# Will this change to a Trainium2 kernel pass its check?

The kernel runs 3 model parts in a row (switch, bloom560, glmedge) on the 8 cores of one Trainium2 chip. It is written with Tile and Bass and kept as a source tree under src/, which a build step joins into one file. The check builds it, runs it in the instruction-level simulator with the race detector on, and compares the outputs with a reference. The source before the change passes.

## The change

~~~diff
--- a/src/bloom560/sections.py
+++ b/src/bloom560/sections.py
@@ -32,11 +32,11 @@
         biases = prepare.biases(k)
         warm(k, 3, 9)
         after(k, k.nc.sync, "zall2_1")
-        load.load_up(k, (6,))
+        load.load_up(k, (3, 4, 5, 6))
         k.dve.wait(k.nc.sync, biases)
         load.load_up(k, (2, 7))
         load.load_row_biases(k)
-        load.load_down(k, range(4))
+        load.load_down(k, range(3))
         attention.attention(k, biases)
 def feed(k):
     nc = k.nc
@@ -52,7 +52,7 @@
         warm(k, 2, 7)
         arrived, *ticks = outproj.project(k)
         k.pe.wait(nc.sync, arrived)
-        late = load.load_down(k, range(4, 8))
+        late = load.load_down(k, range(3, 8))
         k.pe.wait(nc.sync, ticks[1])
         loaded = glm_load.load_gate_up(k) | {"g": gain}
         ready = outproj.norm(k, ticks)
--- a/src/switch/attention.py
+++ b/src/switch/attention.py
@@ -4,29 +4,28 @@
 class Attention(Units):
     units = [(0, i, 1024) for i in range(8)] + [(1, i, 1024) for i in range(4)]
     on_dve = (1, 3, 5, 7, 9)
-    def __init__(self, k, tokens, keys, queries, first_v, ones):
+    def __init__(self, k, tokens, keys, queries, ones):
         super().__init__(k)
         a = k.a
         self.key, self.v = a.k1, a.v1
         self.s, self.p, self.pt, self.nat, self.negm, self.rec, self.back = a.s1, a.p1, a.pt1, a.nat1, a.negm1, a.rec1, a.flip
         self.tokens, self.ones, self.ready = tokens, ones, {0: [*keys, queries]}
-        self.v0 = qkv.values(k, 0, first_v, ones)
-    def second_q(self):
-        self.q1 = qkv.project(self.k, qkv.Q, 1, self.tokens)
+    def first_v(self):
+        self.v0 = qkv.values(self.k, 0, qkv.project_v(self.k, 0, self.tokens, range(3, 4)), self.ones)
+    def second(self):
+        k = self.k
+        k.act.wait(k.nc.tensor, self.v0)
+        self.q1 = qkv.project(k, qkv.Q, 1, self.tokens)
+        self.ready[4] = [qkv.queries(k, 1, self.q1, on_act=True)]
     def second_v(self):
-        self.ready[4] = [qkv.queries(self.k, 1, self.q1, on_act=True)]
-        self.pv1 = qkv.project_v(self.k, 1, self.tokens, range(4))
-    def take_v(self):
         k = self.k
-        self.v1 = qkv.values(k, 1, self.pv1, self.ones)
+        self.v1 = qkv.values(k, 1, qkv.project_v(k, 1, self.tokens, range(4)), self.ones)
         k.act.wait(k.nc.vector, self.ready[4][0][1])
         self.qb = qkv.query_b(k, self.q1)
         self.ready[8] = [(k.dve, self.qb)]
     def score(self, u):
         for counter, tick in self.ready.get(u, ()):
             counter.wait(self.k.nc.tensor, tick)
-        if u == 0:
-            self.k.act.wait(self.k.nc.tensor, self.v0)
         super().score(u)
     def turn(self, u):
         if u == 1:
@@ -49,5 +48,5 @@
         out = mix[0:64, :, 64 * g : 64 * g + 64] if g < 2 else mix[64:128, :, bass.ds(self.k.half * 64, 64)]
         return out.rearrange("p s (b j) -> p b s j", b=2), turned.rearrange("p (b s j) -> p b s j", b=2, s=8)
     def run(self):
-        super().run({0: self.second_q, 1: self.second_v, 2: self.take_v})
+        super().run({0: self.first_v, 1: self.second, 2: self.second_v})
 
--- a/src/switch/outproj.py
+++ b/src/switch/outproj.py
@@ -13,8 +13,7 @@
     for lo, hi in WIDE:
         for r in range(8):
             last = nc.tensor.matmul(a.ps[:, lo:hi], a.got1[:, r, :], a.wo1[:, r, lo:hi], start=False, stop=r == 7)
-            if r == 7 or not ticks:
-                ticks.append(k.pe(last))
+        ticks.append(k.pe(last))
     return ticks
 def select(k, ticks):
     nc, a, pe, act, dve = k.nc, k.a, k.pe, k.act, k.dve
--- a/src/switch/plan.py
+++ b/src/switch/plan.py
@@ -9,7 +9,8 @@
     **stack(WU2 + 28_672, ("xo", [768], BF)),
     **stack(WU2 + 30_720, ("bias_a", [1920], BF), ("bias_b", [1408], BF), end=N0),
     **stack(A0, ("x1all", [8, 768], BF), ("h1t", [6, 1024], BF)),
-    **stack(A0, ("s1", [2, 1024], F32), ("p1", [2, 1024], BF), ("pt1", [2, 1024], BF), ("nat1", [4, 64], BF)),
+    **stack(A0, ("s1", [2, 1024], F32), ("p1", [2, 1024], BF), ("nat1", [4, 64], BF)),
+    **stack(WU2 + 24_576, ("pt1", [2, 1024], BF)),
     **stack(A0 + 24_576, ("qa1", [1024], BF), ("k1", [1024], BF), ("v1", [8, 2, 65], BF), ("qb1", [512], BF), ("mix1", [8, 128], BF), ("got1", [8, 128], BF)),
     **stack(
         A0 + 35_872,
--- a/src/switch/qkv.py
+++ b/src/switch/qkv.py
@@ -32,19 +32,20 @@
     a, v = k.a, k.nc.vector
     k.pe.wait(v, projected)
     return k.dve(v.tensor_scalar_mul(tiles(a.qb1[:], back=True), natural(a.ps[:, bass.ds(k.half * 512 + 3072, 512)]), a.sides[:, 1:2]))
+VALUES = (7, 5)
 def project_v(k, n, tokens, parts):
     nc, a = k.nc, k.a
     for i in parts:
         at = 512 * n + 128 * i
         for t in range(KT):
             tokens.wait(nc.tensor, "out", n, t)
-            last = nc.tensor.matmul(a.bank(1 + 4 * n)[:, 128 * i : 128 * i + 128], a.h1t[:, t, at : at + 128], heads(k, V, t), start=t == 0, stop=t == KT - 1)
+            last = nc.tensor.matmul(a.bank(VALUES[n])[:, 128 * i : 128 * i + 128], a.h1t[:, t, at : at + 128], heads(k, V, t), start=t == 0, stop=t == KT - 1)
     return k.pe(last)
 def values(k, n, projected, ones):
     a, s = k.a, k.nc.scalar
     k.pe.wait(s, projected)
     k.pool.wait(s, ones)
-    v = a.bank(1 + 4 * n).rearrange("p (i c) -> p i c", i=4)
+    v = a.bank(VALUES[n]).rearrange("p (i c) -> p i c", i=4)
     for head, at in ((0, k.half_s * 64), (1, 64 - k.half_s * 64)):
         last = s.copy(a.v1[:, 4 * n : 4 * n + 4, head, 0:64], v[:, :, bass.ds(at, 64)])
     return k.act(last)
--- a/src/switch/sections.py
+++ b/src/switch/sections.py
@@ -22,9 +22,9 @@
         left_out = prepare.zero(k)
         got_x = front.load_x(k, 0)
         got_c = columns.direct(k, a.ga1, "switch_g_a", 6)
-        got_w = qkv.load_w(k, (qkv.K, qkv.Q))
+        got_w = qkv.load_w(k, (qkv.K,))
         got_x |= front.load_x(k, 1)
-        got_w |= qkv.load_w(k, (qkv.V,))
+        got_w |= qkv.load_w(k, (qkv.Q, qkv.V))
         k.find_index()
         got_b = load.load_bias(k)
         load.load_out_projection(k)
@@ -51,16 +51,20 @@
             x.scale(i)
             if i % 2:
                 x.turn(i // 2)
+        x.square(4)
         k.dve.wait(nc.vector, gain)
-        for b in range(3):
-            x.out(0, b)
-        landed(nc.tensor, *got_w.values())
+        x.out(0, 1)
+        x.square(5)
+        x.rstd(2)
+        x.out(0, 0)
+        x.out(0, 2)
+        landed(nc.tensor, got_w[qkv.K])
         first_k = qkv.project(k, qkv.K, 0, x)
+        landed(nc.tensor, got_w[qkv.Q])
         first_q = qkv.project(k, qkv.Q, 0, x)
-        for i in range(4, 8):
-            x.square(i)
-            if i % 2:
-                x.rstd(i // 2)
+        x.square(6)
+        x.square(7)
+        x.rstd(3)
         for i in range(4, 8):
             x.scale(i)
             if i % 2:
@@ -68,9 +72,10 @@
         keys = [qkv.keys(k, 0, first_k, on_act=True)]
         for b in range(3):
             x.out(1, b)
-        first_v = qkv.project_v(k, 0, x, range(1))
+        landed(nc.tensor, got_w[qkv.V])
+        qkv.project_v(k, 0, x, range(2))
         second_k = qkv.project(k, qkv.K, 1, x)
-        first_v = qkv.project_v(k, 0, x, range(1, 4))
+        qkv.project_v(k, 0, x, range(2, 3))
         k.dve.wait(nc.scalar, sides)
         queries = qkv.queries(k, 0, first_q, on_act=True)
         keys.append(qkv.keys(k, 1, second_k, on_act=False))
@@ -78,7 +83,7 @@
             nc.vector.wait_ge(*ticket)
         k.pool.wait(nc.vector, zeros)
         k.pool.wait(nc.tensor, late)
-        attention.Attention(k, x, keys, queries, first_v, ones).run()
+        attention.Attention(k, x, keys, queries, ones).run()
         warm(k, 0, 4)
 def dispatch(k):
     a = k.a
@@ -95,9 +100,7 @@
         k.dve(k.nc.vector.tensor_copy(a.gm1f[:], a.gm1[:]))
         outproj.begin(k)
         touch(k, pe="wo1", act="sent", dve="h1", bank=6)
-        arrived, *ticks = outproj.project(k)
-        k.pe.wait(k.nc.sync, arrived)
-        bloom_load.load_up(k, (0, 1))
+        ticks = outproj.project(k)
         outproj.select(k, ticks)
         finished(k, k.act, "sent")
         finished(k, k.dve, "sent")
@@ -120,7 +123,7 @@
         k.pe.wait(nc.sync, arrived)
         got_down = load.load_expert(k, "down")
         bloom_load.load_out_projection(k)
-        bloom_load.load_up(k, (3, 4, 5))
+        bloom_load.load_up(k, (0, 1))
         aside = prepare.alongside(k)
         hid = experts.gate_up(k, ready, aside)
         for _ in aside:
~~~

## Review

The change moves pt1 in plan.py, reorders the bloom load_up calls, changes V banks to 7 and 5, and reorders attention steps. What order of instructions does src/switch/sections.py hold before the change, and which waits stand around each step?

~~~text
$ cat -n src/switch/sections.py | sed -n '1,80p'
1	from src.bloom560 import load as bloom_load
2	from src.bloom560 import prepare
3	from src.common import columns, constants
4	from src.common.norm import LN_EXP
5	from src.common.order import finished, section
6	from src.common.stream import landed
7	from src.common.warm import touch, warm
8	from src.switch import attention, experts, front, load, outproj, qkv, route
9	def attend(k):
10	    nc, a = k.nc, k.a
11	    with section(
12	        k, "switch_attention",
13	        pe="ps ident zeros x1all h1t w_raw qa1 qb1 k1 p1 pt1 v1 nat1 flip",
14	        act="ps x1all junk_s r1 ga1f h1t qa1 k1 sides v1 s1 negm1 p1 pt1",
15	        dve="ps ga1 ga1f x1all junk_v r1 h1t side sides k1 qa1 qb1 bias_a bias_b s1 negm1 pt1 rec1 nat1 mix1",
16	        pool=constants.ALL + " gx2 bx2 wext2 v1 mix1",
17	    ):
18	        nc.scalar.preload_act_table_set(LN_EXP)
19	        ident, filled, late = constants.build(k)
20	        ones = k.pool(nc.gpsimd.memset(a.v1[:, :, :, 64:65], 1.0))
21	        zeros = k.pool(nc.gpsimd.memset(a.mix1[:], 0.0))
22	        left_out = prepare.zero(k)
23	        got_x = front.load_x(k, 0)
24	        got_c = columns.direct(k, a.ga1, "switch_g_a", 6)
25	        got_w = qkv.load_w(k, (qkv.K, qkv.Q))
26	        got_x |= front.load_x(k, 1)
27	        got_w |= qkv.load_w(k, (qkv.V,))
28	        k.find_index()
29	        got_b = load.load_bias(k)
30	        load.load_out_projection(k)
31	        load.load_own_tokens(k)
32	        route.load_gates(k)
33	        columns.direct(k, a.gm1, "switch_g_m", 6)
34	        load.load_expert(k, "gate")
35	        load.load_expert(k, "up")
36	        bloom_load.load_qkv(k, left_out)
37	        bloom_load.load_vectors(k)
38	        columns.load_turned(k)
39	        x = front.Tokens(k, got_x)
40	        sides = constants.sides(k, filled)
41	        k.pool.wait(nc.tensor, filled)
42	        warm(k, 3, 7)
43	        for i in range(4):
44	            x.square(i)
45	            if i % 2:
46	                x.rstd(i // 2)
47	        nc.vector.wait_ge(*got_c)
48	        gain = k.dve(nc.vector.tensor_copy(a.ga1f[:], a.ga1[:]))
49	        k.dve.wait(nc.scalar, gain)
50	        for i in range(4):
51	            x.scale(i)
52	            if i % 2:
53	                x.turn(i // 2)
54	        k.dve.wait(nc.vector, gain)
55	        for b in range(3):
56	            x.out(0, b)
57	        landed(nc.tensor, *got_w.values())
58	        first_k = qkv.project(k, qkv.K, 0, x)
59	        first_q = qkv.project(k, qkv.Q, 0, x)
60	        for i in range(4, 8):
61	            x.square(i)
62	            if i % 2:
63	                x.rstd(i // 2)
64	        for i in range(4, 8):
65	            x.scale(i)
66	            if i % 2:
67	                x.turn(i // 2)
68	        keys = [qkv.keys(k, 0, first_k, on_act=True)]
69	        for b in range(3):
70	            x.out(1, b)
71	        first_v = qkv.project_v(k, 0, x, range(1))
72	        second_k = qkv.project(k, qkv.K, 1, x)
73	        first_v = qkv.project_v(k, 0, x, range(1, 4))
74	        k.dve.wait(nc.scalar, sides)
75	        queries = qkv.queries(k, 0, first_q, on_act=True)
76	        keys.append(qkv.keys(k, 1, second_k, on_act=False))
77	        for ticket in got_b:
78	            nc.vector.wait_ge(*ticket)
79	        k.pool.wait(nc.vector, zeros)
80	        k.pool.wait(nc.tensor, late)
~~~

The diff shows load_up and load_down lists moved between sections. What waits stand before each load in src/bloom560/sections.py, and in which section does each run?

~~~text
$ cat -n src/bloom560/sections.py | sed -n '1,71p'
1	from src.bloom560 import attention, front, load, mlp, outproj, prepare
2	from src.common.kernel import ACTF
3	from src.common.norm import LN_EXP
4	from src.common.order import finished, section
5	from src.common.warm import after, touch, warm
6	from src.glmedge import front as glm_front
7	from src.glmedge import load as glm_load
8	from src.glmedge import mlp as glm_mlp
9	from src.switch import combine
10	def begin(k):
11	    with section(
12	        k, "bloom_norm",
13	        pe="ps comb back_in ident z2 zeros",
14	        act="ps zeros y0b mv2 z2t",
15	        dve="y0b st2 mv2 z2 qa2 qb2 v2",
16	    ):
17	        touch(k, pe="comb", act="z2t", dve="y0b z2")
18	        k.act.wait(k.nc.scalar, k.act(k.nc.scalar.activation(k.a.y0b[:, 767:768], k.a.zeros[:, 0:1], ACTF.Copy)))
19	        front.norm(k, *combine.combine(k))
20	        finished(k, k.dve, "z2t", "ps")
21	        prepare.pad(k)
22	def attend(k):
23	    with section(
24	        k, "bloom_attention",
25	        pe="ps ident vrows wraw2 ba2 wext2 bx2 wqkv2 zall2_0 zall2_1 vt2 qa2 qb2 k2 p2 pt2 v2 nat2 zeros",
26	        act="ps zeros bias2 qa2 vt2 v2 s2 negm2 p2 pt2",
27	        dve="ps cols bias2 qb2 k2 alibi2 negm2 s2 pt2 rec2 nat2 mix2",
28	        pool="strip3 zall2_1 seen",
29	    ):
30	        glm_front.constants(k)
31	        touch(k, pe="wqkv2", act="qa2 vt2 v2 p2", dve="k2 qb2 s2 mix2")
32	        biases = prepare.biases(k)
33	        warm(k, 3, 9)
34	        after(k, k.nc.sync, "zall2_1")
35	        load.load_up(k, (6,))
36	        k.dve.wait(k.nc.sync, biases)
37	        load.load_up(k, (2, 7))
38	        load.load_row_biases(k)
39	        load.load_down(k, range(4))
40	        attention.attention(k, biases)
41	def feed(k):
42	    nc = k.nc
43	    with section(
44	        k, "bloom_mlp",
45	        pe="ps zeros ones brow2 ident y0b got2 wo2 z3 h3t hid2 y1b " + " ".join(f"wd2_{i}" for i in range(8)),
46	        act="ps zeros mv2 shift2 z3 h3t gm2f bm2f hid2 cols r3",
47	        dve="g3 g3f w3u",
48	    ):
49	        gain = glm_load.load_gain(k)
50	        touch(k, pe="wo2 wu2_0 wu2_3 wu2_6 wu2_2 wu2_7 wd2_0 wd2_1", act="hid2", dve="z3 h3t")
51	        outproj.begin(k)
52	        warm(k, 2, 7)
53	        arrived, *ticks = outproj.project(k)
54	        k.pe.wait(nc.sync, arrived)
55	        late = load.load_down(k, range(4, 8))
56	        k.pe.wait(nc.sync, ticks[1])
57	        loaded = glm_load.load_gate_up(k) | {"g": gain}
58	        ready = outproj.norm(k, ticks)
59	        glm_front.own_rows(k)
60	        finished(k, k.dve, "own3")
61	        gelu = mlp.up(k, ready)
62	        finished(k, k.pe, *(f"wu2_{i}" for i in range(8)))
63	        k.pe.wait(nc.sync, k.pe.n)
64	        glm_load.load_down(k)
65	        nc.scalar.preload_act_table_set(LN_EXP)
66	        glm_mlp.fold(k, loaded, "gate", range(8))
67	        done = mlp.down(k, gelu, late)
68	        warm(k, 3, 10)
69	        glm_front.scale(k, *glm_front.round_rows(k, done))
70	        finished(k, k.dve, *"ps st2 mv2 shift2 z3 h3t gm2f bm2f junk3 r3 strip3 w3g z4".split())
71	        glm_mlp.fold(k, loaded, "up", range(8))
~~~

The diff reorders first_v, second and second_v, but shows no full run loop. What does src/switch/attention.py hold for score, turn and the other hooks?

~~~text
$ cat -n src/switch/attention.py | sed -n '1,52p'
1	import concourse.bass as bass
2	from src.common.softmax import Units
3	from src.switch import qkv
4	class Attention(Units):
5	    units = [(0, i, 1024) for i in range(8)] + [(1, i, 1024) for i in range(4)]
6	    on_dve = (1, 3, 5, 7, 9)
7	    def __init__(self, k, tokens, keys, queries, first_v, ones):
8	        super().__init__(k)
9	        a = k.a
10	        self.key, self.v = a.k1, a.v1
11	        self.s, self.p, self.pt, self.nat, self.negm, self.rec, self.back = a.s1, a.p1, a.pt1, a.nat1, a.negm1, a.rec1, a.flip
12	        self.tokens, self.ones, self.ready = tokens, ones, {0: [*keys, queries]}
13	        self.v0 = qkv.values(k, 0, first_v, ones)
14	    def second_q(self):
15	        self.q1 = qkv.project(self.k, qkv.Q, 1, self.tokens)
16	    def second_v(self):
17	        self.ready[4] = [qkv.queries(self.k, 1, self.q1, on_act=True)]
18	        self.pv1 = qkv.project_v(self.k, 1, self.tokens, range(4))
19	    def take_v(self):
20	        k = self.k
21	        self.v1 = qkv.values(k, 1, self.pv1, self.ones)
22	        k.act.wait(k.nc.vector, self.ready[4][0][1])
23	        self.qb = qkv.query_b(k, self.q1)
24	        self.ready[8] = [(k.dve, self.qb)]
25	    def score(self, u):
26	        for counter, tick in self.ready.get(u, ()):
27	            counter.wait(self.k.nc.tensor, tick)
28	        if u == 0:
29	            self.k.act.wait(self.k.nc.tensor, self.v0)
30	        super().score(u)
31	    def turn(self, u):
32	        if u == 1:
33	            self.k.act.wait(self.k.nc.tensor, self.v1)
34	        super().turn(u)
35	    def mix(self, u):
36	        if u == 0:
37	            self.k.act.wait(self.k.nc.tensor, self.v1)
38	            self.k.dve.wait(self.k.nc.tensor, self.qb)
39	        super().mix(u)
40	    def q(self, head, tile):
41	        return (self.k.a.qb1 if head else self.k.a.qa1)[:, 128 * tile : 128 * tile + 128]
42	    def bias(self, head, tile, n):
43	        table, at = (self.k.a.bias_b, 128 * (3 - tile)) if head else (self.k.a.bias_a, 128 * (7 - tile))
44	        return table[:, at : at + n]
45	    def weights(self, p, j):
46	        return p[:, 512 * (j // 4) + j % 4 : 512 * (j // 4) + 512 : 4]
47	    def sent(self, g, turned):
48	        mix = self.k.a.mix1
49	        out = mix[0:64, :, 64 * g : 64 * g + 64] if g < 2 else mix[64:128, :, bass.ds(self.k.half * 64, 64)]
50	        return out.rearrange("p s (b j) -> p b s j", b=2), turned.rearrange("p (b s j) -> p b s j", b=2, s=8)
51	    def run(self):
52	        super().run({0: self.second_q, 1: self.second_v, 2: self.take_v})
~~~

The diff shows that Attention inherits from Units and passes a dictionary of steps to run. In what order does src/common/softmax.py score, exponentiate, turn and mix each unit, and with which banks and waits?

~~~text
$ cat -n src/common/softmax.py | sed -n '1,80p'
1	from src.common.arena import BF
2	from src.common.kernel import ACTF, ALU, chain
3	NARROW = ((slice(0, 65), slice(0, 64), 64), (slice(65, 130), slice(0, 64), 64))
4	WIDE = ((slice(0, 128), slice(0, 64), 64), (slice(2, 130), slice(63, 127), 127))
5	class Units:
6	    key = v = s = p = pt = nat = negm = rec = back = None
7	    units = on_dve = ()
8	    columns = NARROW
9	    def __init__(self, k):
10	        self.k, self.t = k, {}
11	    def score(self, u):
12	        k, nc, (head, tile, n) = self.k, self.k.nc, self.units[u]
13	        if u >= 2:
14	            k.dve.wait(nc.tensor, self.t["max", u - 2])
15	        out = k.a.bank(2 * (u % 2), 2)
16	        for x in range(0, n, 512):
17	            last = nc.tensor.matmul(out[:, x : min(n, x + 512)], self.q(head, tile), self.key[:, x : min(n, x + 512)], start=True, stop=True)
18	        self.t["score", u] = k.pe(last)
19	    def maximum(self, u):
20	        k, v, (head, tile, n) = self.k, self.k.nc.vector, self.units[u]
21	        k.pe.wait(v, self.t["score", u])
22	        if u >= 2:
23	            k.act.wait(v, self.t["exp", u - 2])
24	        self.t["max", u] = k.dve(v.tensor_tensor_reduce(
25	            out=self.s[:, u % 2, 0:n], in0=k.a.bank(2 * (u % 2), 2)[:, 0:n], in1=self.bias(head, tile, n), scale=-1.0, scalar=3.0e38,
26	            op0=ALU.add, op1=ALU.min, accum_out=self.negm[:, u : u + 1],
27	        ))
28	    def exp(self, u):
29	        k, s, n = self.k, self.k.nc.scalar, self.units[u][2]
30	        k.dve.wait(s, self.t["max", u])
31	        if u >= 2:
32	            k.pe.wait(s, self.t["turn", u - 2])
33	        self.t["exp", u] = k.act(s.activation(self.p[:, u % 2, 0:n], self.s[:, u % 2, 0:n], ACTF.Exp, bias=self.negm[:, u : u + 1], scale=-1.0))
34	    def turn(self, u):
35	        k, nc, n = self.k, self.k.nc, self.units[u][2]
36	        k.act.wait(nc.tensor, self.t["exp", u])
37	        if u >= 2:
38	            counter, tick = self.t["copy", u - 2]
39	            counter.wait(nc.tensor, tick)
40	        for j in range(n // 128):
41	            last = nc.tensor.transpose(k.a.bank(4 + u % 2, dtype=BF)[:, 128 * j : 128 * j + 128], self.weights(self.p[:, u % 2, :], j), k.a.ident[:])
42	        self.t["turn", u] = k.pe(last)
43	    def copy(self, u):
44	        k, nc, n = self.k, self.k.nc, self.units[u][2]
45	        eng, c, copy = (nc.vector, k.dve, nc.vector.tensor_copy) if u in self.on_dve else (nc.scalar, k.act, nc.scalar.copy)
46	        k.pe.wait(eng, self.t["turn", u])
47	        if u >= 2:
48	            k.pe.wait(eng, self.t["mix", u - 2])
49	        self.t["copy", u] = c, c(copy(self.pt[:, u % 2, 0:n], k.a.bank(4 + u % 2, dtype=BF)[:, 0:n]))
50	    def mix(self, u):
51	        k, nc, (head, _, n) = self.k, self.k.nc, self.units[u]
52	        counter, tick = self.t["copy", u]
53	        counter.wait(nc.tensor, tick)
54	        if u % 4 == 0 and u >= 8:
55	            k.dve.wait(nc.tensor, self.t["sent", u // 4 - 2])
56	        taken = self.columns[head][0]
57	        out, v = k.a.bank(6 + u // 4 % 2)[:, 128 * (u % 4) :][:, 0 : taken.stop - taken.start], self.v[:].rearrange("p j h e -> p j (h e)")
58	        self.t["mix", u] = k.pe(chain(nc, out, ((self.pt[:, u % 2, 128 * j : 128 * j + 128], v[:, j, taken]) for j in range(n // 128))))
59	    def normalize(self, g):
60	        k, v, (_, own, total) = self.k, self.k.nc.vector, self.columns[self.units[4 * g][0]]
61	        out = k.a.bank(6 + g % 2).rearrange("p (u e) -> p u e", u=4)
62	        k.pe.wait(v, self.t["mix", 4 * g + 3])
63	        k.dve.wait(v, k.dve(v.reciprocal(self.rec[:, 0:4], out[:, :, total])))
64	        self.t["nat", g] = k.dve(v.tensor_tensor(self.nat[:], out[:, :, own], self.rec[:, 0:4].unsqueeze(2).broadcast_to([128, 4, 64]), op=ALU.mult))
65	    def send(self, g):
66	        k, nc = self.k, self.k.nc
67	        k.dve.wait(nc.tensor, self.t["nat", g])
68	        turned = k.a.bank(6 + g % 2, dtype=BF)[0:64, 0:512]
69	        for u in range(4):
70	            last = nc.tensor.transpose(turned[:, 128 * u : 128 * u + 128], self.nat[:, u, :], self.back[:])
71	        k.pe.wait(nc.vector, k.pe(last))
72	        out, in_ = self.sent(g, turned)
73	        self.t["sent", g] = k.dve(nc.vector.tensor_copy(out, in_))
74	    def run(self, beside=None):
75	        n = len(self.units)
76	        for step in range(n + 5):
77	            if step < n:
78	                self.score(step)
79	                self.maximum(step)
80	            if 1 <= step <= n:
~~~

The diff changes the V bank from 1 + 4n to 7 and 5 in src/switch/qkv.py. Which banks do project, queries, keys and query_b use there, and which tokens and ticks do they wait for?

~~~text
$ cat -n src/switch/qkv.py | sed -n '1,50p'
1	import concourse.bass as bass
2	from src.common.kernel import ACTF
3	from src.switch.config import KT
4	Q, K, V = range(3)
5	def natural(half):
6	    return half.rearrange("p (i t q) -> p t q i", i=4, q=32)
7	def tiles(half, back=False):
8	    x = half.rearrange("p (t u) -> p t u", t=4)
9	    return (x[:, :, ::-1] if back else x).rearrange("p t (q i) -> p t q i", i=4)
10	def load_w(k, names):
11	    a, ins = k.a, k.ins
12	    return {m: k.stream.load(a.w_raw, a.w_raw[:, m, :, :], ins[f"switch_w_{'qkv'[m]}"][:, :].rearrange("(p k) c -> p k c", p=128)) for m in names}
13	def heads(k, m, t):
14	    return k.a.w_raw[:, m, t, bass.ds(k.half_t * 64, 128)]
15	def project(k, m, n, tokens):
16	    nc, a = k.nc, k.a
17	    for t in range(KT):
18	        tokens.wait(nc.tensor, "out", n, t)
19	        last = nc.tensor.matmul(a.bank({Q: 6, K: 2}[m] + n), heads(k, m, t), a.h1t[:, t, 512 * n : 512 * n + 512], start=t == 0, stop=t == KT - 1)
20	    return k.pe(last)
21	def keys(k, n, projected, on_act):
22	    nc, out, in_ = k.nc, tiles(k.a.k1[:, 512 * n : 512 * n + 512]), natural(k.a.bank(2 + n))
23	    eng, c, copy = (nc.scalar, k.act, nc.scalar.copy) if on_act else (nc.vector, k.dve, nc.vector.tensor_copy)
24	    k.pe.wait(eng, projected)
25	    return c, c(copy(out, in_))
26	def queries(k, n, projected, on_act):
27	    nc, out, in_, own = k.nc, tiles(k.a.qa1[:, 512 * n : 512 * n + 512], back=True), natural(k.a.bank(6 + n)), k.a.sides[:, 0:1]
28	    eng, c = (nc.scalar, k.act) if on_act else (nc.vector, k.dve)
29	    k.pe.wait(eng, projected)
30	    return c, c(eng.activation(out, in_, ACTF.Copy, scale=own) if on_act else eng.tensor_scalar_mul(out, in_, own))
31	def query_b(k, projected):
32	    a, v = k.a, k.nc.vector
33	    k.pe.wait(v, projected)
34	    return k.dve(v.tensor_scalar_mul(tiles(a.qb1[:], back=True), natural(a.ps[:, bass.ds(k.half * 512 + 3072, 512)]), a.sides[:, 1:2]))
35	def project_v(k, n, tokens, parts):
36	    nc, a = k.nc, k.a
37	    for i in parts:
38	        at = 512 * n + 128 * i
39	        for t in range(KT):
40	            tokens.wait(nc.tensor, "out", n, t)
41	            last = nc.tensor.matmul(a.bank(1 + 4 * n)[:, 128 * i : 128 * i + 128], a.h1t[:, t, at : at + 128], heads(k, V, t), start=t == 0, stop=t == KT - 1)
42	    return k.pe(last)
43	def values(k, n, projected, ones):
44	    a, s = k.a, k.nc.scalar
45	    k.pe.wait(s, projected)
46	    k.pool.wait(s, ones)
47	    v = a.bank(1 + 4 * n).rearrange("p (i c) -> p i c", i=4)
48	    for head, at in ((0, k.half_s * 64), (1, 64 - k.half_s * 64)):
49	        last = s.copy(a.v1[:, 4 * n : 4 * n + 4, head, 0:64], v[:, :, bass.ds(at, 64)])
50	    return k.act(last)
~~~

The diff reorders calls of square, rstd and out of the Tokens class, whose lines were not yet shown. Which engines, banks and waits does each step use in src/switch/front.py?

~~~text
$ cat -n src/switch/front.py | sed -n '1,54p'
1	from src.common.arena import BF
2	from src.common.kernel import ACTF
3	from src.common.norm import mean_square
4	from src.switch.config import D, EPS, KT
5	TURNED = (0, 4, 5)
6	def load_x(k, half):
7	    x, got = k.ins["switch_x"][512 * half : 512 * half + 512, :].rearrange("(p i) f -> p i f", i=4), {}
8	    for i in (0, 2):
9	        ticket = k.stream.load(k.a.x1all, k.a.x1all[:, 4 * half + i : 4 * half + i + 2, :], x[:, i : i + 2, :])
10	        got |= {4 * half + i: ticket, 4 * half + i + 1: ticket}
11	    return got
12	class Tokens:
13	    def __init__(self, k, got):
14	        self.k, self.got, self.ticks = k, got, {}
15	    def wait(self, engine, *key):
16	        counter, tick = self.ticks[key]
17	        counter.wait(engine, tick)
18	    def square(self, i):
19	        nc, a = self.k.nc, self.k.a
20	        eng, c, junk = (nc.scalar, self.k.act, a.junk_s) if i % 2 else (nc.vector, self.k.dve, a.junk_v)
21	        eng.wait_ge(*self.got[i])
22	        if i >= 2:
23	            self.wait(eng, "square", i - 2)
24	        self.ticks["square", i] = c, c(mean_square(nc, eng, junk[:], a.x1all[:, i, :], D, a.r1[:, i : i + 1]))
25	    def rstd(self, j):
26	        a, s, act = self.k.a, self.k.nc.scalar, self.k.act
27	        r = a.r1[:, 2 * j : 2 * j + 2]
28	        for i in (2 * j, 2 * j + 1):
29	            self.wait(s, "square", i)
30	        act.wait(s, act(s.activation(r, r, ACTF.Ln, bias=EPS)))
31	        self.ticks["rstd", j] = act, act(s.activation(r, r, ACTF.Exp, scale=-0.5))
32	    def scale(self, i):
33	        x, v = self.k.a.x1all[:, i, :], self.k.nc.vector
34	        self.wait(v, "rstd", i // 2)
35	        self.ticks["scale", i] = self.k.dve, self.k.dve(v.tensor_scalar_mul(x, x, self.k.a.r1[:, i : i + 1]))
36	    def turn(self, j):
37	        a, nc, n = self.k.a, self.k.nc, j // 2
38	        for i in (2 * j, 2 * j + 1):
39	            self.wait(nc.tensor, "scale", i)
40	        for c in range(KT):
41	            if j == 2:
42	                self.wait(nc.tensor, "out", 0, c | 1)
43	            for i in (2 * j, 2 * j + 1):
44	                at = 512 * (c % 2) + 128 * (i % 4)
45	                last = nc.tensor.transpose(a.bank(TURNED[c // 2], dtype=BF)[:, at : at + 128], a.x1all[:, i, c::KT], a.ident[:])
46	            if j % 2 and c % 2:
47	                self.ticks["turned", n, c // 2] = self.k.pe, self.k.pe(last)
48	    def out(self, n, b):
49	        a, nc = self.k.a, self.k.nc
50	        eng, counter = (nc.scalar, self.k.act) if b == 1 else (nc.vector, self.k.dve)
51	        self.wait(eng, "turned", n, b)
52	        for c in (2 * b, 2 * b + 1):
53	            out, in_, g = a.h1t[:, c, 512 * n : 512 * n + 512], a.bank(TURNED[b], dtype=BF)[:, 512 * (c % 2) :][:, 0:512], a.ga1f[:, c : c + 1]
54	            self.ticks["out", n, c] = counter, counter(eng.activation(out, in_, ACTF.Copy, scale=g) if b == 1 else eng.tensor_scalar_mul(out, in_, g))
~~~

The lines of softmax.py put score in banks 0 to 3, the transposes of turn in 4 and 5, mix in 6 and 7, while V now uses bank 7 (n 0) and 5 (n 1). Hazards: bank 7 against Q1 and mix, bank 5 against TURNED and pt1. At which step does Units.run place each hook?

~~~text
$ cat -n src/common/softmax.py | sed -n '74,92p'
74	    def run(self, beside=None):
75	        n = len(self.units)
76	        for step in range(n + 5):
77	            if step < n:
78	                self.score(step)
79	                self.maximum(step)
80	            if 1 <= step <= n:
81	                self.exp(step - 1)
82	            if 2 <= step <= n + 1:
83	                self.turn(step - 2)
84	                self.copy(step - 2)
85	            if 3 <= step <= n + 2:
86	                self.mix(step - 3)
87	            if step % 4 == 3 and step >= 7:
88	                self.normalize(step // 4 - 1)
89	            if step % 4 == 0 and step >= 8:
90	                self.send(step // 4 - 2)
91	            if step in (beside or {}):
92	                beside[step]()
~~~

Units.run calls hooks last in a step: first_v after score 0, second after exp 0, second_v after turn 0, so turn 1 waits v1. The sections name tiles per engine in long lists, whose meaning is still open. What do section and finished in src/common/order.py make of these lists?

~~~text
$ cat -n src/common/order.py | sed -n '1,32p'
1	from contextlib import contextmanager
2	class Counter:
3	    def __init__(self, tc, name, engine):
4	        self.sem, self.engine, self.n = tc.alloc_semaphore(name), engine, 0
5	        self.seen = {}
6	    def __call__(self, ins, by=1):
7	        ins.then_inc(self.sem, by)
8	        self.n += by
9	        return self.n
10	    def wait(self, engine, tick):
11	        if tick > self.seen.get(engine, 0):
12	            engine.wait_ge(self.sem, tick)
13	            self.seen[engine] = tick
14	    def reset(self):
15	        self.n, self.seen = 0, {}
16	def finished(k, counter, *names):
17	    k.early.setdefault((counter.sem, counter.n), []).extend(getattr(k.a, x)[:] for x in names)
18	@contextmanager
19	def section(k, name, **uses):
20	    counters = dict(pe=k.pe, act=k.act, dve=k.dve, pool=k.pool)
21	    for c in counters.values():
22	        c.reset()
23	    k.stream.reset()
24	    k.early, done = {}, {}
25	    with k.tc.tile_critical(name=name, done=done):
26	        yield
27	        for which, names in uses.items():
28	            c = counters[which]
29	            assert c.n, (name, which)
30	            done.setdefault((c.sem, c.n), []).extend(getattr(k.a, x)[:] for x in names.split())
31	        for key, tensors in (*k.early.items(), *k.stream.done.items()):
32	            done.setdefault(key, []).extend(tensors)
~~~

Those lines show counters reset per section, and done lists handed to tile_critical. Still open is who lies on WU2, where the change moves pt1. Which src/ lines place tensors with stack on WU2, W0, A0 or C0?

~~~text
$ grep -rnE 'stack\(|WU2|W0 \+|W0,|C0|A0 \+|WO2|WQ2' src
src/bloom560/plan.py:1:from src.common.arena import A0, BF, F32, W0, WD2, WO2, WQ2, WU2, stack
src/bloom560/plan.py:4:    **{f"wu2_{c}": (WU2 + 8192 * c, [4096], BF) for c in range(8)},
src/bloom560/plan.py:5:    **stack(WO2, ("wo2", [8, 1024], BF)),
src/bloom560/plan.py:6:    **stack(WQ2, ("wraw2", [3, 6, 128], BF), ("wqkv2", [6, 3, 128], BF), end=A0),
src/bloom560/plan.py:7:    **stack(WU2 + 16_384, ("wext2", [3, 6, 128], BF), end=WU2 + 21_504),
src/bloom560/plan.py:8:    **stack(W0 + 40_960, ("s2", [2, 1024], F32), ("p2", [2, 1024], BF), ("pt2", [2, 1024], BF), end=W0 + 57_344),
src/bloom560/plan.py:9:    **stack(W0 + 57_344, ("alibi2", [2, 1024], F32), end=WU2),
src/bloom560/plan.py:10:    **stack(
src/bloom560/plan.py:13:        ("vt2", [1024], BF), ("v2", [8, 2, 65], BF), ("nat2", [4, 64], BF), end=A0 + 22_016,
src/bloom560/plan.py:15:    **stack(A0 + 22_016, ("zall2_0", [8, 6, 64], BF), ("zall2_1", [8, 6, 64], BF), ("mix2", [8, 128], BF), ("got2", [8, 128], BF)),
src/bloom560/plan.py:16:    **stack(A0 + 22_016, ("hid2", [32, 128], BF), ("h3t", [8, 128], BF), ("z3", [1024], BF)),
src/bloom560/plan.py:17:    **stack(A0 + 38_944, ("y1b", [1024], BF), ("brow2", [2, 1024], BF), end=A0 + 45_088),
src/bloom560/plan.py:18:    **stack(
src/bloom560/plan.py:19:        A0 + 47_136,
src/bloom560/plan.py:21:        ("gm2", [8], BF), ("bm2", [8], BF), ("gm2f", [8], F32), ("bm2f", [8], F32), ("negm2", [16], F32), ("rec2", [8], F32), ("bias2", [4], F32), ("st2", [4, 6], F32), ("mv2", [2], F32), ("shift2", [1], F32), end=A0 + 48_160,
src/switch/plan.py:1:from src.common.arena import A0, BF, F32, I32, WD2, WU2, stack
src/switch/plan.py:4:N0 = WU2 + 37_376
src/switch/plan.py:6:    **stack(E0, ("w_e_gate", [6, 1536], BF), ("w_e_up", [6, 1536], BF), ("w_e_down", [12, 768], BF), end=WU2),
src/switch/plan.py:7:    **stack(N0, ("w_raw", [3, 6, 192], BF)),
src/switch/plan.py:8:    **stack(N0 + 11_520, ("wo1", [8, 768], BF), end=WU2 + 65_536),
src/switch/plan.py:9:    **stack(WU2 + 28_672, ("xo", [768], BF)),
src/switch/plan.py:10:    **stack(WU2 + 30_720, ("bias_a", [1920], BF), ("bias_b", [1408], BF), end=N0),
src/switch/plan.py:11:    **stack(A0, ("x1all", [8, 768], BF), ("h1t", [6, 1024], BF)),
src/switch/plan.py:12:    **stack(A0, ("s1", [2, 1024], F32), ("p1", [2, 1024], BF), ("pt1", [2, 1024], BF), ("nat1", [4, 64], BF)),
src/switch/plan.py:13:    **stack(A0 + 24_576, ("qa1", [1024], BF), ("k1", [1024], BF), ("v1", [8, 2, 65], BF), ("qb1", [512], BF), ("mix1", [8, 128], BF), ("got1", [8, 128], BF)),
src/switch/plan.py:14:    **stack(
src/switch/plan.py:15:        A0 + 35_872,
src/switch/plan.py:19:    **stack(WU2 + 21_504, ("junk_v", [768], BF), ("junk_s", [768], BF)),
src/switch/plan.py:20:    **stack(
src/switch/plan.py:23:        ("back", [2, 768], BF), ("relu1", [2, SLOTS], F32), end=A0 + 22_016,
src/switch/plan.py:25:    **stack(
src/switch/plan.py:26:        A0 + 48_160,
src/switch/plan.py:27:        ("r1", [8], F32), ("negm1", [12], F32), ("rec1", [4], F32), ("rr", [8], F32), ("rhl", [2], BF), end=A0 + 48_640,
src/switch/plan.py:30:FALLBACK = stack(
src/switch/plan.py:31:    A0 + 18_912,
src/switch/plan.py:33:    ("fhid", [128], BF), ("fgate", [1], F32), ("fterm", [2, 768], BF), end=A0 + 35_872,
src/switch/plan.py:35:ROUTE = stack(
src/switch/plan.py:36:    WU2 + 61_184,
src/switch/plan.py:42:    ("rank", [8], F32), ("val", [2, 2], F32), ("nrow", [2], F32), ("nrowb", [2], BF), ("cnt", [64], F32), ("selg", [2, 128], BF), ("ncmax", [12], F32), ("flag", [2], I32), end=WU2 + 65_536,
src/common/arena.py:6:WD2, WU2, WO2, WQ2 = 0, 65_536, 131_072, 147_456
(57 lines in all)
~~~

The diff moves pt1 to WU2 + 24_576, by the grep just behind junk_s and before xo, while nat1 falls to A0 + 12_288 inside h1t. Hazards: pt1 against WU2 users, nat1 against h1t, the bloom load order. wu2_3 (WU2 + 24_576) holds pt1 and xo, with its load now in bloom_attention. How does src/bloom560/mlp.py wait for wu2 and wd2 tiles, in particular wd2_3, wu2_4 and wu2_5?

~~~text
$ cat -n src/bloom560/mlp.py | sed -n '1,35p'
1	from src.bloom560.config import FT, KT
2	from src.bloom560.outproj import HALVES, row_bias
3	from src.common.columns import turned
4	from src.common.kernel import ACTF
5	def up(k, ready):
6	    nc, a, pe, act, s = k.nc, k.a, k.pe, k.act, k.nc.scalar
7	    ticks = []
8	    for g in range(FT // 4):
9	        bank = a.bank(3 + g % 4)
10	        if g >= 4:
11	            act.wait(nc.tensor, ticks[g - 4])
12	        for m in range(4 * g, 4 * g + 4):
13	            for t in range(KT):
14	                if g == 0:
15	                    ready[t][0].wait(nc.tensor, ready[t][1])
16	                w = getattr(a, f"wu2_{t}")
17	                last = nc.tensor.matmul(bank[:, 128 * (m % 4) : 128 * (m % 4) + 128], w[:, 128 * m : 128 * m + 128], a.h3t[:, t, :], start=t == 0, stop=t == KT - 1)
18	        pe.wait(s, pe(last))
19	        for m in range(4 * g, 4 * g + 4):
20	            last = s.activation(a.hid2[:, m, :], bank[:, 128 * (m % 4) : 128 * (m % 4) + 128], ACTF.Gelu_apprx_tanh, bias=turned(a, "bloom560_b_up", m))
21	        ticks.append(act(last))
22	    return ticks
23	def down(k, ticks, late):
24	    nc, a = k.nc, k.a
25	    done = []
26	    for lo, hi in HALVES:
27	        row_bias(k, 1, lo)
28	        for m in range(FT):
29	            k.act.wait(nc.tensor, ticks[m // 4])
30	            if lo == 0 and m % 4 == 0 and m // 4 in late:
31	                nc.tensor.wait_ge(*late[m // 4])
32	            w = getattr(a, f"wd2_{m // 4}")
33	            last = nc.tensor.matmul(a.ps[:, lo:hi], a.hid2[:, m, :], w[:, m % 4, lo:hi], start=False, stop=m == FT - 1, skip_group_check=True)
34	        done.append(k.pe(last))
35	    return done
~~~

mlp.up reads every wu2_t without a wait of its own, and mlp.down waits only for chunks in late, which will gain chunk 3; the order for wu2_4 and wu2_5 rests on tile_critical. Which docs pages say how tile_critical places its waits and uses done?

~~~text
$ grep -rnE 'tile_critical|done=' docs
(library or docs, not printed)
~~~

The docs search pointed to docs/trainium-docs/programming-models/02-tile.md, lines 118 to 160. With done given, where do the waits of a section fall?

~~~text
$ cat -n docs/trainium-docs/programming-models/02-tile.md | sed -n '114,170p'
(library or docs, not printed)
~~~

By lines 149 to 154 of 02-tile.md, under done= Tile holds an instruction of the body until earlier work on its tensors is over, and at the body's edges it also orders uses of tensors that alloc_sbuf_tensor_at put on the same bytes under different names; by line 169, the order within the body is left to the kernel. So aliases within a section weigh most. Bank 7, bank 5, pt1, nat1 and load hazards are closed by lines read; unread columns and route code remain open but light. Does the check of the changed kernel confirm this?

## Verdict

1. The change moves pt1, the V banks, the attention hooks, Tokens steps, bloom loads and projection ticks.
2. pt1 needs 2 x 1024 x 2 = 4,096 bytes: WU2 + 24,576 to 28,672, between junk_s and xo (switch/plan.py 9, 19). It meets wu2_3, now loaded in bloom_attention; under done=, Tile orders uses of tensors that alloc_sbuf_tensor_at put on the same bytes under different names at the edges of a body (02-tile.md 154), and pt1 is listed for pe, act and dve.
3. nat1 now lies on h1t row 0, columns 0 to 255. normalize waits for mix 3 (softmax.py 62), behind all V and Q matmuls on PE.
4. The heaviest risk is bank 7: V0, then Q1, then mix of units 4 to 7. second waits v0 before Q1; mix 0 waits v1 and qb, which follow queries and query_b. Bank 5: V1 waits out(1, t), and turn 1 waits v1. Score 0 needs no v0, since bank 1 no longer holds it.
5. Hook order: ACT runs values 0, exp 0, queries 1, exp 1, copy 0, values 1; each PE tick it needs stands ahead, so no cycle.
6. Loads: wd2_3 enters late, which mlp.py 30-31 waits for. The order of wu2_4 and wu2_5 between sections is left to Tile.
7. K, Q and V each land before use. Route and columns lines stayed unread; likely harmless.

Forecast: passes.

## The check

~~~text
tile_stack_switch_bloom560_glmedge.py: 40 modules, 1619 lines
Relative error of output 0 in the simulator: 4.361e-03
Relative error of output 1 in the simulator: 7.084e-03
Relative error of output 2 in the simulator: 8.276e-03
1 passed
~~~

## What the pass rests on

The run answered that the changed kernel passes, with relative errors of 4.361e-03, 7.084e-03 and 8.276e-03. The wait of nc.tensor on v0 in Attention.second now alone stands between the two ACT copies of V0 and the Q1 matmuls in bank 7. Does the check fail when just that wait goes?

The wait on self.v0 in Attention.second holds PE until ACT has copied V0 out of bank 7 in qkv.values, before qkv.project writes Q1 into the same bank. Between V part 3 and Q1, PE runs score 1, which has no wait in softmax.py lines 11 to 18, and the out ticks that project waits for were passed earlier. Without the wait, PE writes bank 7 while ACT may still read it, so the race detector should report a data race between the Q1 matmuls and the V0 copies.

~~~diff
--- a/src/switch/attention.py
+++ b/src/switch/attention.py
@@ -14,7 +14,6 @@
         self.v0 = qkv.values(self.k, 0, qkv.project_v(self.k, 0, self.tokens, range(3, 4)), self.ones)
     def second(self):
         k = self.k
-        k.act.wait(k.nc.tensor, self.v0)
         self.q1 = qkv.project(k, qkv.Q, 1, self.tokens)
         self.ready[4] = [qkv.queries(k, 1, self.q1, on_act=True)]
     def second_v(self):
~~~

Likely a data race: the build should succeed, and the race detector should stop the run with RaceCondition on PSUM tensor ps, bank 7, between the PE matmul of qkv.project and the ACT copy of qkv.values.

~~~text
tile_stack_switch_bloom560_glmedge.py: 40 modules, 1618 lines
E   concourse.bass_interp.WorkerRaceCondition: Worker process crashed during simulation: 1 (exit code 1), 2 (exit code 1), 3 (exit code 1), 4 (exit code 1), 5 (exit code 1), 6 (exit code 1), 7 (exit code 1), 8 (exit code 1)
E   Worker 1 raised bass_rust.PsumBankConflict: PSUM bank conflict (core 0): PE WRITE(ps) and the earlier Activation READ(ps) both use PSUM bank 7, partitions 0-31, and nothing orders them: the earlier instruction is Activation instruction #20 and engine PE is only synchronized with Activation instructions through #18. Two engines may not access one 2048-byte PSUM bank within the same 32-partition quadrant at the same time, reads included and whether or not their bytes overlap (here partitions 0-127 on Activation and 0-127 on PE): the bank is one single-ported RAM per partition and the hardware does not arbitrate. On trn2 the NEFF runs to completion and NRT reports TRAINIUM_NC_ERROR_TYPE_PSUM_COLLISION (NRT_EXEC_COMPLETED_WITH_ERR, code 1004), a colliding read can return corrupted data and a colliding Activation or DVE write is mostly dropped; measured for every pairing of a PE write, an Activation read or write and a DVE read or write in one block, clean across quadrants and across banks. Order the two with a semaphore wait, or put them on different banks. (neuron-cc's scheduler fen
E   Prior Instruction I-605 : ACT TensorCopy out=[dt.bfloat16@timed_kernel/v1_126_set+65:[[1040, 128], [130, 4], [1, 64]]] in=[dt.float32@ps_set:R[Activation_tmp_7386][[4096, 128], [128, 4], [1, 64]]]  update:S[act]++1 layer=timed_kernel
E   Current Instruction I-612 :  PE Matmult out=[dt.float32@ps_set+3584:[[4096, 128], [1, 512]]] in=[dt.bfloat16@timed_kernel/h1t_119_set+512:[[6144, 128], [1, 512]], dt.bfloat16@timed_kernel/w_raw_113_set:R[PE_tmp_7300][[3456, 128], [1, 128]]] start_tensor_calc=True stop_tensor_calc=False tile_size=(128, 128) tile_position=(0, 0)  layer=timed_kernel
E   Prior READ AP: PhysicalAccessPattern(ap=[[4096, 128], [128, 4], [1, 64]], offset=3648, dtype=dt.float32, dynamic_ap_info=None, memref='ps', memsetref='ps_set', shape_register=None, bass_ap=None)
E   Current WRITE AP: PhysicalAccessPattern(ap=[[4096, 128], [1, 512]], offset=3584, dtype=dt.float32, dynamic_ap_info=None, memref='ps', memsetref='ps_set', shape_register=None, bass_ap=None)
E   Prior Instruction Traceback:
E     File "test_sim_stack_switch_bloom560_glmedge.py", line 1161, in test_tile_stack_switch_bloom560_glmedge
E       _rtest()
E     File "test_sim_stack_switch_bloom560_glmedge.py", line 867, in test_tile_stack_switch_bloom560_glmedge
E       _ret = tile_stack_switch_bloom560_glmedge_kernel(tc, ins, outs)
E     File "src/main.py:29, in tile_stack_switch_bloom560_glmedge_kernel
E       schedule__run(k)
E     File "src/schedule.py:10, in schedule__run
E       switch_sections__attend(k)
E     File "src/switch/sections.py:86, in switch_sections__attend
E       switch_attention__Attention(k, x, keys, queries, ones).run()
E     File "src/switch/attention.py:50, in run
E       super().run({0: self.first_v, 1: self.second, 2: self.second_v})
E     File "src/common/softmax.py:92, in run
E       beside[step]()
E     File "src/switch/attention.py:14, in first_v
E       self.v0 = switch_qkv__values(self.k, 0, switch_qkv__project_v(self.k, 0, self.tokens, range(3, 4)), self.ones)
E     File "src/switch/qkv.py:50, in switch_qkv__values
E       last = s.copy(a.v1[:, 4 * n : 4 * n + 4, head, 0:64], v[:, :, switch_qkv__bass.ds(at, 64)])
E   Current Instruction Traceback:
E     File "test_sim_stack_switch_bloom560_glmedge.py", line 1161, in test_tile_stack_switch_bloom560_glmedge
E       _rtest()
E     File "test_sim_stack_switch_bloom560_glmedge.py", line 867, in test_tile_stack_switch_bloom560_glmedge
E       _ret = tile_stack_switch_bloom560_glmedge_kernel(tc, ins, outs)
E     File "src/main.py:29, in tile_stack_switch_bloom560_glmedge_kernel
E       schedule__run(k)
E     File "src/schedule.py:10, in schedule__run
E       switch_sections__attend(k)
E     File "src/switch/sections.py:86, in switch_sections__attend
E       switch_attention__Attention(k, x, keys, queries, ones).run()
E     File "src/switch/attention.py:50, in run
E       super().run({0: self.first_v, 1: self.second, 2: self.second_v})
E     File "src/common/softmax.py:92, in run
E       beside[step]()
...
E       self.q1 = switch_qkv__project(k, switch_qkv__Q, 1, self.tokens)
E     File "src/switch/qkv.py:19, in switch_qkv__project
E       last = nc.tensor.matmul(a.bank({switch_qkv__Q: 6, switch_qkv__K: 2}[m] + n), switch_qkv__heads(k, m, t), a.h1t[:, t, 512 * n : 512 * n + 512], start=t == 0, stop=t == switch_config__KT - 1)
E   (The other workers' errors are in this exception's `raised`, and on stderr.)
1 failed
~~~

## Why

In src/switch/attention.py, Attention.second makes the tensor engine wait on the act counter for v0 before qkv.project writes Q1 into PSUM bank 7, from which qkv.values copies V0. With that wait alone removed, the run failed: worker 1 reported a conflict on bank 7 between the Q1 matmul and the earlier Activation copy, with PE synchronized through Activation instruction #18 while the copy was #20. The runs do not isolate the move of pt1, the moved bloom loads or the ticks of src/switch/outproj.py.

The forecast for that run named RaceCondition; worker 1 raised PsumBankConflict.

In the source before the change (bank 1, then score 0) and in the passing version (bank 7, then Q1), PE waited on v0 before its next write to V0's bank; without that wait, the changed kernel failed.

Read before the verdict: src/switch/sections.py:1-80, src/bloom560/sections.py:1-71, src/switch/attention.py:1-52, src/common/softmax.py:1-80, src/switch/qkv.py:1-50, src/switch/front.py:1-54, src/common/softmax.py:74-92, src/common/order.py:1-32, src/bloom560/mlp.py:1-35, docs/trainium-docs/programming-models/02-tile.md:114-170.
